# Will this change to a Trainium2 kernel pass its check?

The kernel runs 3 model parts in a row (fnetb, mingru, cerebras) on the 8 cores of one Trainium2 chip. It is written with Tile and Bass and kept as a source tree under src/, which a build step joins into one file. The check builds it, runs it in the instruction-level simulator with the race detector on, and compares the outputs with a reference. The source before the change passes.

## The change

~~~diff
--- a/src/cerebras/heads.py
+++ b/src/cerebras/heads.py
@@ -1,14 +1,13 @@
 from concourse import mybir
 from src.common import ring
 from src.common.ready import nudge
-from src.common.tick import wait, waits
+from src.common.tick import wait
 from src.cerebras.config import Q_BIAS
 IDENTITY = mybir.ActivationFunctionType.Identity
 def of_head(ap, i):
     return ap.rearrange("p (b h) -> p h b", h=3)[:, i]
 def query(core, ready):
     c, mem, order = core, core.mem, list(ready)
-    waits(c.PE, c.second_read)
     w = c.stream.use(*(f"cq{k}" for k in range(3)))
     for i in range(3):
         for k in order:
--- a/src/cerebras/mix.py
+++ b/src/cerebras/mix.py
@@ -1,23 +1,25 @@
 from src.common.tick import wait, waits
-def new(core, spread, valued):
+def new(core, spread):
     c, mem = core, core.mem
     wait(c.PE, c.dve, spread)
-    wait(c.PE, c.act, valued)
+    wait(c.PE, c.act, c.valued)
     for i in range(3):
         to = c.bank[1][:, 0:192].rearrange("p (b h) -> p h b", h=3)[:, i]
         ins = c.PE.matmul(to, lhsT=mem["new_v"][:, 128 * i : 128 * i + 128], rhs=mem["spread"][:, i, :], start=False, stop=i == 2, skip_group_check=True)
     return ins
-def cached(core, ready, add_new):
+def whole(core, ready, spread, receive):
     c, mem, out = core, core.mem, core.bank[1]
     order = [(i, half) for half in (0, 1) for i in (0, 1, 2)] + [(i, half) for i in range(3, 16) for half in (0, 1)]
     for i, half in order:
+        if (i, half) == (10, 0):
+            receive()
         wait(c.PE, c.dve, ready[half])
         waits(c.PE, c.stream.placed[f"value{i}"])
         for q in range(3 * i, 3 * i + 3):
             for s in (2 * half, 2 * half + 1):
                 lhsT, rhs = mem["values"][:, q, 128 * s : 128 * s + 128], mem["weights_t"][:, s, 4 * q : 4 * q + 4]
                 c.PE.matmul(out[:, 4 * q : 4 * q + 4], lhsT=lhsT, rhs=rhs, start=q == s == 0, stop=False, skip_group_check=True)
-    ins = add_new()
+    ins = new(c, spread)
     c.marks["mixed"] = c.pe, c.pe.by(ins)
     wait(c.DVE, *c.pe.now)
     v = c.dve.by(c.DVE.tensor_copy(mem["mix_t"][:], out[:, 0:192]))
--- a/src/cerebras/out.py
+++ b/src/cerebras/out.py
@@ -7,7 +7,7 @@
     wait(c.PE, c.pool, c.sliced)
     c.PE.matmul(out, lhsT=mem["ident"][:], rhs=mem["x_slice"][:], start=True, stop=False)
     c.PE.matmul(out, lhsT=mem["ones"][:], rhs=mem["o_bias"][:], start=False, stop=False)
-    warm(c, 40)
+    warm(c, 12)
     wait(c.PE, *c.links.mix.now)
     for head in range(12):
         g, i = divmod(head, 3)
--- a/src/cerebras/pair.py
+++ b/src/cerebras/pair.py
@@ -11,7 +11,6 @@
     wait(c.DVE, c.pe, k)
     piece = c.bank[3][:, 0:384].rearrange("p (i t) -> p i t", i=3)[:, :, 64:128]
     v = c.dve.by(c.DVE.tensor_copy(mem["k_out"][:].rearrange("p (i t) -> p i t", i=3), piece))
-    wait(c.POOL, *c.links.pair[4].now)
     wait(c.POOL, c.dve, v)
     c.links.to_pair(c.links.keys, c.links.sent, mem["k_in"][:], mem["k_out"][:])
     c.holds(c.dve, mem["k_out"], c.bank[3])
@@ -46,5 +45,5 @@
     ring.done(c, 4, c.act)
     c.holds(c.pe, *c.names("ident", "v_in"), c.bank[4])
     c.holds(c.act, mem["new_v"])
-    return c.act.n
+    c.valued = c.act.n
 
--- a/src/cerebras/plan.py
+++ b/src/cerebras/plan.py
@@ -4,8 +4,8 @@
     "quarter": ("const", 6624, (128, 192), BF),
     "flipped_keys": ("keys", 0, (128, 192, 128), BF), "values": ("values", 0, (128, 48, 512), BF),
     "row_in": ("act", 16896, (128, 768), BF), "rows_in": ("act", 23040, (128, 768), BF), "stat_in": ("act", 39584, (128, 8), F32),
-    "h_half": ("act", 6144, (128, 6, 128), BF), "gained": ("act", 7680, (128, 384), F32), "k_out": ("act", 9216, (128, 192), BF),
-    "k_in": ("act", 9600, (128, 192), BF), "v_out": ("act", 9984, (128, 384), BF), "v_in": ("act", 10752, (64, 384), BF),
+    "h_half": ("act", 10240, (128, 6, 128), BF), "gained": ("act", 1536, (128, 384), F32), "k_out": ("act", 11776, (128, 192), BF),
+    "k_in": ("act", 18432, (128, 192), BF), "v_out": ("act", 23040, (128, 384), BF), "v_in": ("act", 21696, (64, 384), BF),
     "all_mix": ("act", 26112, (128, 8, 192), BF),
     "all_x": ("act", 18432, (128, 8, 102), F32), "x_sent": ("act", 29600, (128, 102), F32), "h_t": ("act", 3072, (128, 12, 64), BF), "q_t": ("act", 4608, (128, 192), BF),
     "k_t": ("act", 4992, (128, 192), BF), "qk": ("act", 5376, (128, 192), F32), "new_v": ("act", 36608, (64, 384), BF),
--- a/src/common/shared.py
+++ b/src/common/shared.py
@@ -4,7 +4,7 @@
     "send": ("act", 12288, (128, 768), BF), "rows": ("act", 13824, (128, 768), BF), "keep": ("act", 15360, (128, 768), BF),
     **{f"recv{e}": ("act", 16896 + 1536 * e, (128, 768), BF) for e in range(4)},
     "stat": ("act", 39424, (128, 8), F32), "raw": ("act", 39456, (128, 12), F32), "spare": ("act", 39520, (128, 8), F32),
-    "recv4": ("act", 19968, (128, 768), BF), "own": ("act", 38528, (128, 2, 128), BF),
+    "recv4": ("act", 33120, (128, 768), BF), "own": ("act", 38528, (128, 2, 128), BF),
     "square_sums": ("act", 39552, (128, 2), F32), "diag": ("act", 13824, (128, 128), BF),
 }
 
--- a/src/plan.py
+++ b/src/plan.py
@@ -28,8 +28,8 @@
     rows.insert(rows.index(down[3]), lambda: core.stream.keep(DEEP))
     deep, shallow = (lambda: core.stream.keep(DEEP)), (lambda: core.stream.keep(DEPTH))
     rows += [*gates[1:3], shallow, *gates[3:], *keys(2, 4), *y, *o, *keys(4, 7), deep, *gated[:2], *early(0, 2), *keys(7, 10), *gated[2:], shallow]
-    rows += [*gated_down, *early(2, 4), deep, *early(4, 8), *keys(10, 14), shallow, *keys(14, 16), *later(8, 12), ("block sent",), *heads[:2], ("rows sent",)]
-    rows += [*heads[2:], *later(12, 16), *dense[:4]]
-    rows += [("mixed",), lambda: core.stream.cut_at(SHORT), *dense[4:7], ("summed",), *dense[7:9], lambda: core.stream.cut_at(RUN), *dense[9:]]
+    rows += [*keys(10, 14), *gated_down, deep, *early(2, 8), shallow, *keys(14, 16), *later(8, 12), ("block sent",), *heads[:2], ("rows sent",)]
+    rows += [*heads[2:], *later(12, 16), *dense[:7]]
+    rows += [("mixed",), lambda: core.stream.cut_at(SHORT), *dense[7:9], ("summed",), lambda: core.stream.cut_at(RUN), *dense[9:]]
     core.stream.list(rows)
 
--- a/src/schedule.py
+++ b/src/schedule.py
@@ -137,19 +137,20 @@
     summed = sums.receive(c, 3)
     rows = c.mem["rows"]
     a, d = sums.copy(c, 0, rows, [n for _, n in summed])
-    c.second = blocks.product(c, 1, counts)
+    c.gated = counts
     wait(c.POOL, *c.links.cast.now)
     wait(c.POOL, c.act, a)
     wait(c.POOL, c.dve, d)
     row_in, stat_in = c.mem["row_in"], c.mem["stat_in"][:, 0:4]
     own, other = (lambda t: lambda r: t[64 * (r % 2) : 64 * (r % 2) + 64]), (lambda t: lambda r: t[64 - 64 * (r % 2) : 128 - 64 * (r % 2)])
-    c.marks["rows sent"] = c.pool, c.links.fan_out(c.links.rows, (row_in[0:64], own(rows[:])))
+    c.links.fan_out(c.links.rows, (row_in[0:64], own(rows[:])))
+    c.marks["rows sent"] = c.pool, c.links.fan_out(c.links.others, (row_in[64:128], other(rows[:])))
     c.stream.pump()
     counted = norm.stats(c, [rows[:, 0:384], rows[:, 384:768]], cerebras.EPS, True, [(c.act, a), (c.dve, d)], quick=True)
     wait(c.POOL, *counted[1])
     stat = c.mem["stat"][:, 0:4]
-    v = c.links.fan_out(c.links.stats, (stat_in[0:64], own(stat)), await_=(c.links.rows, c.links.stats))
-    c.links.fan_out(c.links.others, (row_in[64:128], other(rows[:])), (stat_in[64:128], other(stat)))
+    c.links.fan_out(c.links.stats, (stat_in[0:64], own(stat)))
+    v = c.links.fan_out(c.links.others, (stat_in[64:128], other(stat)), await_=(c.links.rows, c.links.stats))
     c.holds(c.pool, *c.names("rows", "row_in", "stat", "stat_in"))
     c.holds(c.dve, rows)
     return v
@@ -166,8 +167,6 @@
     assert c.keys.n == BANKS
     c.stream.pump()
     normalized = intake.normalize(c, [(c.pool, arrived)], slice(0, 64))
-    a, d = sums.send(c, 4, c.second)
-    c.second_read = [(c.act, a), (c.dve, d)]
     warm(c, 24)
     ready = intake.flip(c, normalized)
     normalized = intake.normalize(c, [c.links.others.now], slice(64, 128))
@@ -177,9 +176,8 @@
     preload(c, F.Exp)
     scores.cached(c, c.keys, q, 0, 48)
     k = heads.key(c, half)
+    pair.send_key(c, k)
     residual(c)
-    pair.send_key(c, k)
-    blocks.second(c)
     scores.cached(c, c.keys, q, 48, 160)
     multiplied = scores.multiply(c, q, pair.receive_key(c))
     scored = scores.cached(c, c.keys, q, 160, 192)
@@ -189,12 +187,15 @@
     shared = lambda: pair.send_value(c, heads.value(c))
     d, a, spread = weights.rows(c, scored, new, shared)
     ready = weights.columns(c, d, a)
-    mixed = mix.cached(c, ready, lambda: mix.new(c, spread, pair.receive_value(c)))
+    mixed = mix.whole(c, ready, spread, lambda: pair.receive_value(c))
     preload(c, F.Sqrt)
     mix.exchange(c, mixed)
     c.stream.pump()
+    a, d = sums.send(c, 4, blocks.product(c, 1, c.gated))
+    c.second_read = [(c.act, a), (c.dve, d)]
 def dense_part(c):
     output.exchange(c, output.project(c))
+    blocks.second(c)
     c.stream.pump()
     c.holds(c.pool, *c.parts[0])
     wait(c.POOL, *c.dve.now)
~~~

## Review

The diff moves sums.send(c, 4) and blocks.second past the mixing in src/schedule.py, drops waits, and moves recv4, k_in, v_in, k_out, v_out, h_half and gained. Starting from the hunk at line 137 of src/schedule.py: what order do the sends, receives, products and collectives have before and after it, and which calls hold tiles?

~~~text
$ cat -n src/schedule.py | sed -n '128,207p'
128	    counts = gated.up(c, mem["xt0"], ready)
129	    preload(c, F.Sqrt)
130	    c.stream.pump()
131	    sums.send(c, 3, blocks.product(c, 0, counts), s=0)
132	    c.marks["block sent"] = c.sum_sent
133	    c.stream.pump()
134	    c.keys.flip("adadadada")
135	    return counts
136	def hand_over(c, counts):
137	    summed = sums.receive(c, 3)
138	    rows = c.mem["rows"]
139	    a, d = sums.copy(c, 0, rows, [n for _, n in summed])
140	    c.second = blocks.product(c, 1, counts)
141	    wait(c.POOL, *c.links.cast.now)
142	    wait(c.POOL, c.act, a)
143	    wait(c.POOL, c.dve, d)
144	    row_in, stat_in = c.mem["row_in"], c.mem["stat_in"][:, 0:4]
145	    own, other = (lambda t: lambda r: t[64 * (r % 2) : 64 * (r % 2) + 64]), (lambda t: lambda r: t[64 - 64 * (r % 2) : 128 - 64 * (r % 2)])
146	    c.marks["rows sent"] = c.pool, c.links.fan_out(c.links.rows, (row_in[0:64], own(rows[:])))
147	    c.stream.pump()
148	    counted = norm.stats(c, [rows[:, 0:384], rows[:, 384:768]], cerebras.EPS, True, [(c.act, a), (c.dve, d)], quick=True)
149	    wait(c.POOL, *counted[1])
150	    stat = c.mem["stat"][:, 0:4]
151	    v = c.links.fan_out(c.links.stats, (stat_in[0:64], own(stat)), await_=(c.links.rows, c.links.stats))
152	    c.links.fan_out(c.links.others, (row_in[64:128], other(rows[:])), (stat_in[64:128], other(stat)))
153	    c.holds(c.pool, *c.names("rows", "row_in", "stat", "stat_in"))
154	    c.holds(c.dve, rows)
155	    return v
156	def residual(c):
157	    x_slice, row_in = c.mem["x_slice"], c.mem["row_in"]
158	    wait(c.POOL, *c.links.others.now)
159	    columns = lambda r, i: row_in[64 * i : 64 * i + 64, 192 * (r % 4) : 192 * (r % 4) + 192]
160	    c.sliced = c.links.put_in_order(c.links.slices, lambda h: x_slice[64 * h : 64 * h + 64, :], columns)
161	    c.holds(c.pool, row_in, x_slice)
162	def attention(c, arrived):
163	    mem = c.mem
164	    c.stream.pump()
165	    c.keys.flip("adadadada")
166	    assert c.keys.n == BANKS
167	    c.stream.pump()
168	    normalized = intake.normalize(c, [(c.pool, arrived)], slice(0, 64))
169	    a, d = sums.send(c, 4, c.second)
170	    c.second_read = [(c.act, a), (c.dve, d)]
171	    warm(c, 24)
172	    ready = intake.flip(c, normalized)
173	    normalized = intake.normalize(c, [c.links.others.now], slice(64, 128))
174	    warm(c, 6)
175	    q = heads.query(c, ready)
176	    half = intake.flip_others(c, normalized)
177	    preload(c, F.Exp)
178	    scores.cached(c, c.keys, q, 0, 48)
179	    k = heads.key(c, half)
180	    residual(c)
181	    pair.send_key(c, k)
182	    blocks.second(c)
183	    scores.cached(c, c.keys, q, 48, 160)
184	    multiplied = scores.multiply(c, q, pair.receive_key(c))
185	    scored = scores.cached(c, c.keys, q, 160, 192)
186	    new = scores.new(c, multiplied)
187	    c.stream.pump()
188	    scored = scores.copy(c, scored)
189	    shared = lambda: pair.send_value(c, heads.value(c))
190	    d, a, spread = weights.rows(c, scored, new, shared)
191	    ready = weights.columns(c, d, a)
192	    mixed = mix.cached(c, ready, lambda: mix.new(c, spread, pair.receive_value(c)))
193	    preload(c, F.Sqrt)
194	    mix.exchange(c, mixed)
195	    c.stream.pump()
196	def dense_part(c):
197	    output.exchange(c, output.project(c))
198	    c.stream.pump()
199	    c.holds(c.pool, *c.parts[0])
200	    wait(c.POOL, *c.dve.now)
201	    send_rows(c, 1, lambda r: c.mem["keep" if r % 2 else "rows"][:])
202	    warm(c, 90)
203	    ready = widen.flip(c, widen.normalize(c))
204	    preload(c, F.Gelu_apprx_tanh)
205	    warm(c, 12)
206	    dense.exchange(c, dense.shares(c, ready))
207	    c.holds(c.pool, *c.parts[1])
~~~

Lines 146 to 152 and 169 to 182 of src/schedule.py gave the old order: rows, stats, others, block 4 sent during attention. From fan_out, sums.send, blocks.product, blocks.second, send_key and second_read in the diff: in which files are these defined, and who uses second_read, links.others, recv4 and the moved tiles?

~~~text
$ grep -rnE 'def fan_out|def put_in_order|def to_pair|def holds|def second|def product|def send|def receive|def names|second_read|second_sent|links\.others|recv4|"recv|c\.gated|parts\b|cut_at|def warm|block_sent|sum_sent' src
src/schedule.py:20:    c.parts = [[c.nc.dram_tensor(f"gather{i}{n}", [256, 768], BF) for n in range(4)] for i in (0, 1)]
src/schedule.py:28:    stores = [(wide(outs[i][256 * n : 256 * n + 256, :]), wide(part[:, :])) for i, parts in enumerate(c.parts) for n, part in enumerate(parts)]
src/schedule.py:36:def send_rows(c, i, mine):
src/schedule.py:37:    v = c.links.to_root(i, lambda r: c.parts[i][r // 2][128 * (r % 2) : 128 * (r % 2) + 128, :], mine)
src/schedule.py:39:    c.holds(c.pool, *c.names("keep", "rows"), *c.parts[i])
src/schedule.py:132:    c.marks["block sent"] = c.sum_sent
src/schedule.py:152:    c.links.fan_out(c.links.others, (row_in[64:128], other(rows[:])), (stat_in[64:128], other(stat)))
src/schedule.py:158:    wait(c.POOL, *c.links.others.now)
src/schedule.py:170:    c.second_read = [(c.act, a), (c.dve, d)]
src/schedule.py:173:    normalized = intake.normalize(c, [c.links.others.now], slice(64, 128))
src/schedule.py:199:    c.holds(c.pool, *c.parts[0])
src/schedule.py:207:    c.holds(c.pool, *c.parts[1])
src/common/sums.py:2:def product(core, s, terms):
src/common/sums.py:21:def send(core, e, counts, s=1):
src/common/sums.py:22:    c, out, into = core, core.mem["send"], core.mem[f"recv{e}"]
src/common/sums.py:28:    c.sum_sent = c.pool, c.links.to_pair(c.links.pair[e], c.links.sent, into[:], out[:])
src/common/sums.py:31:def receive(core, e):
src/common/sums.py:32:    c, counts, came = core, [], core.mem[f"recv{e}"]
src/common/core.py:29:    def holds(self, tick, *tensors):
src/common/core.py:32:    def names(self, *names):
src/common/stream.py:40:    def cut_at(self, run):
src/common/shared.py:5:    **{f"recv{e}": ("act", 16896 + 1536 * e, (128, 768), BF) for e in range(4)},
src/common/shared.py:7:    "recv4": ("act", 19968, (128, 768), BF), "own": ("act", 38528, (128, 2, 128), BF),
src/common/exchange.py:30:    def to_pair(self, arrived, read, theirs, mine):
src/common/exchange.py:69:    def fan_out(self, arrived, *pieces, await_=()):
src/common/exchange.py:71:        def send(arm, rank):
src/common/exchange.py:79:    def put_in_order(self, arrived, theirs, mine):
src/common/ready.py:2:def warm(core, n):
src/fnetb/down.py:2:def product(core, s, xt, ready):
src/fnetb/columns.py:2:def product(core, s, ready):
src/plan.py:33:    rows += [("mixed",), lambda: core.stream.cut_at(SHORT), *dense[4:7], ("summed",), *dense[7:9], lambda: core.stream.cut_at(RUN), *dense[9:]]
src/mingru/scan.py:4:def products(core, slot, f, decay):
src/mingru/blocks.py:11:def product(core, b, counts):
src/mingru/blocks.py:23:def second(core):
src/mingru/blocks.py:26:    waits(c.DVE, c.second_read)
src/mingru/blocks.py:27:    c.dve.by(c.DVE.tensor_tensor(mem["keep"][:], mem["send"][:], mem["recv4"][:], op=ADD))
src/mingru/blocks.py:28:    c.holds(c.dve, *c.names("keep", "send", "recv4"))
src/mingru/out.py:2:def product(core, s, name, chunks, ready, bias=None):
src/mingru/carry.py:30:def receive(core):
src/cerebras/heads.py:11:    waits(c.PE, c.second_read)
(44 lines in all)
~~~

The list gave definitions in src/common/exchange.py (lines 30, 69, 79), src/common/sums.py and src/mingru/blocks.py, and named second_read readers at src/cerebras/heads.py 11 and src/mingru/blocks.py 26. From fan_out and to_pair in that list: how do these functions increment and read their counts, and what does the split of links.others alter for the waits?

~~~text
$ cat -n src/common/exchange.py | sed -n '1,80p'
1	from concourse.libnrt import PhysicalAddress
2	from concourse.replica_groups import get_dma_mask_from_physical, logical_to_physical_core_id
3	from src.common.tick import Tick, wait
4	ARMS = 128
5	def route(arm, rank):
6	    there = PhysicalAddress.from_phys(logical_to_physical_core_id(arm.logical - arm.logical % 8 + rank))
7	    return dict(pid=there.pnc, routing_id=there.rid, dma_engine_mask=get_dma_mask_from_physical(arm.pa.phys, there.phys))
8	def engines(to):
9	    return bin(to["dma_engine_mask"]).count("1")
10	def share_out(arm, rank):
11	    to, narrow = route(arm, rank), min(route(arm, r)["dma_engine_mask"] for r in range(8))
12	    if to["dma_engine_mask"] != narrow:
13	        to["dma_engine_mask"] &= ~narrow
14	    assert engines(to) == 8, to
15	    return to
16	class Links:
17	    def __init__(self, core):
18	        tick = lambda name: Tick(core.tc, name, fresh=True)
19	        self.core = core
20	        self.sent, self.lent, self.cast, self.read = (tick(n) for n in ("sent", "lent", "cast", "read"))
21	        self.pair, self.shared = ([tick(f"{n}{e}") for e in range(k)] for n, k in (("pair", 5), ("shared", 3)))
22	        self.ends, self.mix, self.x = (tick(n) for n in ("ends_in", "mix_in", "x_in"))
23	        self.shares = tick("shares_in")
24	        self.rows, self.stats, self.slices = (tick(n) for n in ("rows_in", "stats_in", "slices_in"))
25	        self.others, self.keys, self.news = (tick(n) for n in ("others_in", "keys_in", "news_in"))
26	        self.hello = tick("hello")
27	        self.root = [tick(f"root{i}") for i in range(3)]
28	        self.reads = dict.fromkeys(range(8), 0)
29	        self.waited = dict.fromkeys(range(8), 0)
30	    def to_pair(self, arrived, read, theirs, mine):
31	        c = self.core
32	        for arm in c.POOL.switch_core_id(n=ARMS):
33	            c.POOL.remote_dma(theirs, mine, arrived.sem, read.sem, **route(arm, arm.logical % 8 ^ 1))
34	        arrived.arrives(16)
35	        read.arrives(16)
36	        return c.pool.by(c.POOL.nop())
37	    def gather(self, arrived, theirs, mine, settle=True, pattern="R p f -> S p R f"):
38	        c, G = self.core, self.core.POOL
39	        G.remote_dma_broadcast_einops(theirs, mine, arrived.sem, self.cast.sem, repeat=pattern)
40	        self.cast.arrives(G.remote_dma_broadcast_local_sem_inc)
41	        arrived.arrives(16)
42	        if settle:
43	            wait(G, *self.cast.now)
44	        c.pool.by(G.nop())
45	    def deal(self, arrived, theirs, mine):
46	        c, G = self.core, self.core.POOL
47	        G.remote_dma_broadcast_einops(theirs, mine, arrived.sem, self.cast.sem, rearrange="R p (S f) -> S p R f")
48	        self.cast.arrives(G.remote_dma_broadcast_local_sem_inc)
49	        arrived.arrives(16)
50	        wait(G, *self.cast.now)
51	        c.pool.by(G.nop())
52	    def arms(self, send, landed=None, settle=True):
53	        c, after = self.core, dict(self.reads)
54	        for arm in c.POOL.switch_core_id(n=ARMS):
55	            rank = arm.logical % 8
56	            after[rank] = self.reads[rank] + send(arm, rank)
57	            if landed:
58	                if settle and after[rank] > self.waited[rank]:
59	                    c.POOL.wait_ge(self.read.sem, after[rank])
60	                landed(rank)
61	        self.reads = after
62	        if landed and settle:
63	            self.waited = dict(after)
64	        return c.pool.by(c.POOL.nop())
65	    def transfer(self, arm, rank, arrived, theirs, mine, by=route):
66	        to = by(arm, rank)
67	        self.core.POOL.remote_dma(theirs, mine, arrived.sem, self.read.sem, **to)
68	        return engines(to)
69	    def fan_out(self, arrived, *pieces, await_=()):
70	        G, transfer = self.core.POOL, self.transfer
71	        def send(arm, rank):
72	            to = range(rank, 8, 2) if rank < 2 else ()
73	            return sum(transfer(arm, r, arrived, theirs, mine(r), share_out) for theirs, mine in pieces for r in to)
74	        def landed(rank):
75	            for tick in await_:
76	                G.wait_ge(tick.sem, 8)
77	        arrived.arrives(8 * len(pieces))
78	        return self.arms(send, landed if await_ else None, settle=False)
79	    def put_in_order(self, arrived, theirs, mine):
80	        send = lambda arm, rank: sum(self.transfer(arm, rank, arrived, theirs(rank % 2 ^ i), mine(rank, i)) for i in (0, 1))
~~~

Lines 69 to 78 of src/common/exchange.py showed that each piece adds 8 to its count and that await_ waits 8 for rows and stats, so two one-piece sends reach the 16 of the old two-piece send. From the offset hunk of src/cerebras/plan.py: which bytes of act does each Cerebras tile hold, and how many bytes does each of the moved tiles take?

~~~text
$ cat -n src/cerebras/plan.py | sed -n '1,40p'
1	from src.common.arena import BF, F32
2	TENSORS = {
3	    "v_bias": ("const", 5440, (1, 384), BF), "o_bias": ("const", 6208, (1, 192), BF), "ones32": ("const", 6592, (128, 1), F32),
4	    "quarter": ("const", 6624, (128, 192), BF),
5	    "flipped_keys": ("keys", 0, (128, 192, 128), BF), "values": ("values", 0, (128, 48, 512), BF),
6	    "row_in": ("act", 16896, (128, 768), BF), "rows_in": ("act", 23040, (128, 768), BF), "stat_in": ("act", 39584, (128, 8), F32),
7	    "h_half": ("act", 6144, (128, 6, 128), BF), "gained": ("act", 7680, (128, 384), F32), "k_out": ("act", 9216, (128, 192), BF),
8	    "k_in": ("act", 9600, (128, 192), BF), "v_out": ("act", 9984, (128, 384), BF), "v_in": ("act", 10752, (64, 384), BF),
9	    "all_mix": ("act", 26112, (128, 8, 192), BF),
10	    "all_x": ("act", 18432, (128, 8, 102), F32), "x_sent": ("act", 29600, (128, 102), F32), "h_t": ("act", 3072, (128, 12, 64), BF), "q_t": ("act", 4608, (128, 192), BF),
11	    "k_t": ("act", 4992, (128, 192), BF), "qk": ("act", 5376, (128, 192), F32), "new_v": ("act", 36608, (64, 384), BF),
12	    "spread": ("act", 37376, (64, 3, 64), BF), "scores": ("act", 0, (128, 192), F32), "weights": ("act", 768, (64, 384), BF),
13	    "fourfold": ("act", 23040, (64, 3, 4, 128), BF), "weights_t": ("act", 34656, (128, 4, 192), BF), "mix_t": ("act", 36192, (128, 192), BF),
14	    "x_own": ("act", 37760, (128, 192), F32), "end_bias": ("act", 30368, (1, 192), BF),
15	    "x_slice": ("act", 30752, (128, 192), BF), "peak": ("act", 31136, (64, 16), F32), "y_own": ("act", 31200, (128, 192), BF),
16	    "wide_rows": ("act", 31584, (128, 1536), BF), "h2_t": ("act", 0, (128, 12, 128), BF), "hidden3": ("act", 3072, (128, 6, 128), BF),
17	    "shares": ("act", 6144, (128, 1536), BF), "came": ("act", 9216, (128, 8, 192), BF),
18	}
19	def by_fours(source):
20	    return source.rearrange("b h s e -> (b h s e)").rearrange("(q p x) -> p q x", p=128, x=512)
21	def keys(ins, first, last):
22	    source = by_fours(ins["cerebras_k_past"])
23	    return [(f"key{i}", source[:, 3 * i : 3 * i + 3, :], (128, 3, 512), 2) for i in range(first, last)]
24	def values(ins, tensor, first, last, key):
25	    source = by_fours(ins["cerebras_v_past"])
26	    return [(f"value{i}", source[:, 3 * i : 3 * i + 3, :], tensor, tensor[:, 3 * i : 3 * i + 3, :], key) for i in range(first, last)]
27	def heads(ins):
28	    chunks = lambda name, c: ins[f"cerebras_w_{name}"].rearrange("(k c p) d -> k p c d", p=128, c=c)
29	    return [(f"c{n}{k}", chunks(n, 2 * u)[k], (128, 2 * u, 384), u) for n, u in (("q", 2), ("k", 1), ("v", 1)) for k in range(3)]
30	def dense(ins):
31	    up = ins["cerebras_w_up"].rearrange("(k c p) d -> k p c d", p=128, c=2)
32	    down = ins["cerebras_w_down"]
33	    rows = [("co", ins["cerebras_w_o"].rearrange("(c p) d -> p c d", p=128), (128, 12, 192), 3)]
34	    return rows + [(f"cu{k}", up[k], (128, 2, 768), 2) for k in range(6)] + [(f"cd{k}", down[128 * k : 128 * k + 128, :], (128, 1536), 2) for k in range(6)]
~~~

The offset hunk of src/common/shared.py moves recv4 to byte 33120 of act while the same line leaves own at 38528. From that hunk: which tiles anywhere in src/ are placed in act, at which offsets and shapes, so that the new places of recv4, k_in, v_in, k_out, v_out, h_half and gained can be compared with them?

~~~text
$ grep -rnE '"act",' src
src/common/core.py:11:        self.pe, self.act, self.dve, self.pool = (Tick(tc, n) for n in ("pe", "act", "dve", "pool"))
src/common/shared.py:3:    "xt0": ("act", 0, (128, 2, 6, 128), BF), "xt1": ("act", 3072, (128, 2, 6, 128), BF), "hidden": ("act", 6144, (128, 12, 256), BF),
src/common/shared.py:4:    "send": ("act", 12288, (128, 768), BF), "rows": ("act", 13824, (128, 768), BF), "keep": ("act", 15360, (128, 768), BF),
src/common/shared.py:5:    **{f"recv{e}": ("act", 16896 + 1536 * e, (128, 768), BF) for e in range(4)},
src/common/shared.py:6:    "stat": ("act", 39424, (128, 8), F32), "raw": ("act", 39456, (128, 12), F32), "spare": ("act", 39520, (128, 8), F32),
src/common/shared.py:7:    "recv4": ("act", 19968, (128, 768), BF), "own": ("act", 38528, (128, 2, 128), BF),
src/common/shared.py:8:    "square_sums": ("act", 39552, (128, 2), F32), "diag": ("act", 13824, (128, 128), BF),
src/fnetb/plan.py:7:    "wide": ("values", LATER + 9216, (128, 768), F32), "gain_row": ("act", 23040, (1, 768), BF), "bias_row": ("act", 24576, (1, 768), BF),
src/mingru/plan.py:10:    "step_t": ("act", 35680, (12, 128), F32), "steps_t": ("act", 31584, (96, 2, 128), F32), "picked": ("act", 32608, (96, 128), F32), "opened": ("act", 3072, (128, 2, 256), BF),
src/cerebras/plan.py:6:    "row_in": ("act", 16896, (128, 768), BF), "rows_in": ("act", 23040, (128, 768), BF), "stat_in": ("act", 39584, (128, 8), F32),
src/cerebras/plan.py:7:    "h_half": ("act", 6144, (128, 6, 128), BF), "gained": ("act", 7680, (128, 384), F32), "k_out": ("act", 9216, (128, 192), BF),
src/cerebras/plan.py:8:    "k_in": ("act", 9600, (128, 192), BF), "v_out": ("act", 9984, (128, 384), BF), "v_in": ("act", 10752, (64, 384), BF),
src/cerebras/plan.py:9:    "all_mix": ("act", 26112, (128, 8, 192), BF),
src/cerebras/plan.py:10:    "all_x": ("act", 18432, (128, 8, 102), F32), "x_sent": ("act", 29600, (128, 102), F32), "h_t": ("act", 3072, (128, 12, 64), BF), "q_t": ("act", 4608, (128, 192), BF),
src/cerebras/plan.py:11:    "k_t": ("act", 4992, (128, 192), BF), "qk": ("act", 5376, (128, 192), F32), "new_v": ("act", 36608, (64, 384), BF),
src/cerebras/plan.py:12:    "spread": ("act", 37376, (64, 3, 64), BF), "scores": ("act", 0, (128, 192), F32), "weights": ("act", 768, (64, 384), BF),
src/cerebras/plan.py:13:    "fourfold": ("act", 23040, (64, 3, 4, 128), BF), "weights_t": ("act", 34656, (128, 4, 192), BF), "mix_t": ("act", 36192, (128, 192), BF),
src/cerebras/plan.py:14:    "x_own": ("act", 37760, (128, 192), F32), "end_bias": ("act", 30368, (1, 192), BF),
src/cerebras/plan.py:15:    "x_slice": ("act", 30752, (128, 192), BF), "peak": ("act", 31136, (64, 16), F32), "y_own": ("act", 31200, (128, 192), BF),
src/cerebras/plan.py:16:    "wide_rows": ("act", 31584, (128, 1536), BF), "h2_t": ("act", 0, (128, 12, 128), BF), "hidden3": ("act", 3072, (128, 6, 128), BF),
src/cerebras/plan.py:17:    "shares": ("act", 6144, (128, 1536), BF), "came": ("act", 9216, (128, 8, 192), BF),
~~~

The act list gave hidden at 6144 with shape 128 by 12 by 256, so its 6144 bytes end at 12288, and the new h_half at 10240 and k_out at 11776 fall inside these bytes. Following blocks.product from line 140 of src/schedule.py: which tile and which columns does the second product read, in which bank, and who waits for it?

~~~text
$ cat -n src/mingru/blocks.py | sed -n '1,40p'
1	from concourse import bass, mybir
2	from src.common import sums
3	from src.common.tick import wait, waits
4	ADD = mybir.AluOpType.add
5	def mark_own(core):
6	    c, own, ident = core, core.mem["own"], core.mem["ident"]
7	    v = c.dve.by(c.DVE.memset(own[:], 0.0))
8	    wait(c.DVE, c.dve, v)
9	    c.dve.by(c.DVE.tensor_copy(own[:].rearrange("p b t -> p (b t)")[:, bass.ds(c.slots[0][0], 128)], ident[:]))
10	    c.holds(c.dve, own, ident)
11	def product(core, b, counts):
12	    c, mem = core, core.mem
13	    w, terms = c.stream.use(*(f"md{k}" for k in range(4))), []
14	    for f in range(8):
15	        rhs = lambda h, f=f: w[f // 2][:, f % 2, 384 * h : 384 * h + 384]
16	        terms.append((mem["hidden"][:, f, 128 * b : 128 * b + 128], rhs, (c.dve, counts[f // 2, 1])))
17	    terms.append((mem["own"][:, b, :], lambda h: mem["keep"][:, 384 * h : 384 * h + 384], c.owned))
18	    done = sums.product(c, b, terms)
19	    c.holds(c.pe, *c.names("hidden", "own", "keep"))
20	    if b:
21	        c.stream.free(*(f"md{k}" for k in range(4)))
22	    return done
23	def second(core):
24	    c, mem = core, core.mem
25	    wait(c.DVE, *c.links.pair[4].now)
26	    waits(c.DVE, c.second_read)
27	    c.dve.by(c.DVE.tensor_tensor(mem["keep"][:], mem["send"][:], mem["recv4"][:], op=ADD))
28	    c.holds(c.dve, *c.names("keep", "send", "recv4"))
~~~

Line 16 of src/mingru/blocks.py reads hidden chunks 0 to 7, so 6144 plus 8 times 512 gives 10240, the first byte of the new h_half; line 21 frees md0 to md3 after the second product. Following sums.product, called there, and sums.send: which banks, engines and queue waits do the two now-late steps use?

~~~text
$ cat -n src/common/sums.py | sed -n '1,60p'
1	from src.common.tick import wait
2	def product(core, s, terms):
3	    c, counts = core, []
4	    for h in (0, 1):
5	        for i, (lhsT, rhs, ready) in enumerate(terms):
6	            if ready:
7	                wait(c.PE, *ready)
8	            ins = c.PE.matmul(c.bank[2 * s + h][:, 0:384], lhsT=lhsT, rhs=rhs(h), start=i == 0, stop=i == len(terms) - 1)
9	        counts.append(c.pe.by(ins))
10	    c.holds(c.pe, c.bank[2 * s], c.bank[2 * s + 1])
11	    return counts
12	def copy(core, s, out, counts):
13	    c = core
14	    wait(c.ACT, c.pe, counts[0])
15	    a = c.act.by(c.ACT.copy(out[:, 0:384], c.bank[2 * s][:, 0:384]))
16	    wait(c.DVE, c.pe, counts[1])
17	    d = c.dve.by(c.DVE.tensor_copy(out[:, 384:768], c.bank[2 * s + 1][:, 0:384]))
18	    c.holds(c.act, out, c.bank[2 * s])
19	    c.holds(c.dve, out, c.bank[2 * s + 1])
20	    return a, d
21	def send(core, e, counts, s=1):
22	    c, out, into = core, core.mem["send"], core.mem[f"recv{e}"]
23	    for eng in (c.ACT, c.DVE):
24	        wait(eng, *c.links.sent.now)
25	    a, d = copy(c, s, out, counts)
26	    wait(c.POOL, c.act, a)
27	    wait(c.POOL, c.dve, d)
28	    c.sum_sent = c.pool, c.links.to_pair(c.links.pair[e], c.links.sent, into[:], out[:])
29	    c.holds(c.pool, into, out)
30	    return a, d
31	def receive(core, e):
32	    c, counts, came = core, [], core.mem[f"recv{e}"]
33	    wait(c.PE, *c.links.pair[e].now)
34	    for h in (0, 1):
35	        ins = c.PE.matmul(c.bank[h][:, 0:384], lhsT=c.mem["ident"][:], rhs=came[:, 384 * h : 384 * h + 384], start=False, stop=True, skip_group_check=True)
36	        counts.append((c.pe, c.pe.by(ins)))
37	    c.holds(c.pe, came, c.mem["ident"], c.bank[0], c.bank[1])
38	    return counts
39	def share(core, e, xt, ready):
40	    c = core
41	    for tick, n in ready:
42	        wait(c.POOL, tick, n)
43	    c.links.to_pair(c.links.shared[e], c.links.lent, xt[:, 1], xt[:, 0])
44	    c.holds(c.pool, xt)
45	    return [ready, [c.links.shared[e].now]]
~~~

Lines 8, 15 and 17 of src/common/sums.py put the second product in banks 2 and 3, and lines 26 to 28 send it from the Pool after both copies; the ring slots of md0 to md3 remain the doubt. Following c.holds, c.mem, c.marks and c.bank: how does src/common/core.py place tiles, release them and guard a late tile against an earlier one?

~~~text
$ cat -n src/common/core.py | sed -n '1,70p'
1	from src.common.arena import Arena
2	from src.common.columns import Columns
3	from src.common.exchange import Links
4	from src.common.stream import Stream
5	from src.common.tick import Tick
6	class Core:
7	    def __init__(self, tc, ins, outs):
8	        self.tc, self.nc, self.ins, self.outs = tc, tc.nc, ins, outs
9	        nc = tc.nc
10	        self.PE, self.ACT, self.DVE, self.POOL, self.SP = nc.tensor, nc.scalar, nc.vector, nc.gpsimd, nc.sync
11	        self.pe, self.act, self.dve, self.pool = (Tick(tc, n) for n in ("pe", "act", "dve", "pool"))
12	        self.first, self.early, self.small, self.last = (Tick(tc, n) for n in ("first", "early", "small", "last"))
13	        self.table = [Tick(tc, f"table{i}") for i in range(7)]
14	        self.mem = Arena(nc)
15	        self.bank = self.mem.banks
16	        self.columns = Columns(self)
17	        self.stream = Stream(self)
18	        self.links = Links(self)
19	        self.listed = [self.pe, self.act, self.dve, self.pool, self.first, self.early, self.small, self.last]
20	        self.listed += self.table + self.stream.ticks
21	        self.together = [self.first, self.early, self.small, self.last, *self.table]
22	        self.free = {}
23	        self.marks = {}
24	        self.evacuated = [[] for _ in range(8)]
25	        self.kept = 0
26	        self.held = {}
27	    def section(self, name):
28	        return Section(self, name)
29	    def holds(self, tick, *tensors):
30	        assert tick.n > tick.base, tick.name
31	        self.held.update({(id(t), tick.name): (tick, tick.n, t) for t in tensors})
32	    def names(self, *names):
33	        return [self.mem[n] for n in names]
34	class Section:
35	    def __init__(self, core, name):
36	        self.core, self.name = core, name
37	    def __enter__(self):
38	        c = self.core
39	        for t in c.listed:
40	            t.base, t.seen = t.n, {}
41	        self.done, c.held = {}, {}
42	        self.ctx = c.tc.tile_critical(name=self.name, done=self.done)
43	        return self.ctx.__enter__()
44	    def __exit__(self, *error):
45	        c = self.core
46	        for tick, n, t in c.held.values():
47	            n = tick.n if tick in c.together else n
48	            self.done.setdefault((tick.sem, n - tick.base), []).append(t[:])
49	        for t in c.listed:
50	            if t.n > t.base:
51	                self.done.setdefault((t.sem, t.n - t.base), [])
52	        return self.ctx.__exit__(*error)
~~~

Lines 29 to 52 of src/common/core.py showed that holds only feeds the release at a section's end, so offsets inside a section depend on explicit waits. From the moved tiles and banks 2 and 3: who in src/cerebras touches fourfold, v_out, v_in, k_in, wide_rows, shares, came and those banks, and with which waits beside them?

~~~text
$ grep -rnE '\["(fourfold|v_out|v_in|k_in|wide_rows|came|shares|gained|h_half)"\]|bank\[([^01])|links\.(sent|pair|x|shares|news|keys)\b|def (rows|columns|exchange|project)' src/cerebras
src/cerebras/mix.py:27:def exchange(core, mixed):
src/cerebras/mix.py:29:    waits(c.POOL, [c.links.sent.now, c.links.lent.now])
src/cerebras/intake.py:23:            ins = c.PE.matmul(c.bank[h][:, 64 * i : 64 * i + 64], lhsT=mem["rows_in"][0:64, at : at + 128], rhs=mem["ident"][0:64, 0:64], start=True, stop=True)
src/cerebras/intake.py:29:                ins = gained(c, h, mem["h_t"][:, j, :], c.bank[h][:, 64 * i : 64 * i + 64], c.columns.col(GAIN, j), c.columns.col(BIAS, j))
src/cerebras/intake.py:31:        c.holds(tick, mem["h_t"], c.bank[h], mem["cols"])
src/cerebras/intake.py:35:    c, mem, out, bank = core, core.mem, core.mem["h_half"], core.bank[0][:, 0:384].rearrange("p (i t) -> p i t", i=6)
src/cerebras/intake.py:39:        ins = c.PE.matmul(bank[:, i, :], lhsT=mem["rows_in"][64:128, 128 * i : 128 * i + 128], rhs=mem["ident"][64:128, 64:128], start=True, stop=True)
src/cerebras/intake.py:45:    scaled = mem["gained"][:].rearrange("p (i t) -> p i t", i=6)
src/cerebras/widen.py:7:    c, mem, x, rows = core, core.mem, core.mem["all_x"], core.mem["wide_rows"]
src/cerebras/widen.py:9:        wait(eng, *c.links.x.now)
src/cerebras/widen.py:26:            ins = c.PE.matmul(c.bank[j][:, 128 * i : 128 * i + 128], lhsT=mem["wide_rows"][:, at : at + 128], rhs=mem["ident"][:], start=True, stop=True)
src/cerebras/widen.py:33:            ins = gained(c, j >= 2, mem["h2_t"][:, k, :], c.bank[j][:, 128 * i : 128 * i + 128], c.columns.col(MLP_GAIN, k), c.columns.col(MLP_BIAS, k))
src/cerebras/widen.py:35:        c.holds(tick, mem["h2_t"], mem["cols"], c.bank[j])
src/cerebras/dense.py:12:        ins = c.PE.matmul(bank[:, 0:128], lhsT=w[:, k % 2, 128 * f : 128 * f + 128], rhs=mem["h2_t"][:, k, :], start=first, stop=last)
src/cerebras/dense.py:16:    c.act.by(c.ACT.activation(mem["hidden3"][:, f, :], bank[:, 0:128], GELU, bias=c.columns.col(UP_BIAS, f), scale=1.0))
src/cerebras/dense.py:24:        ins = c.PE.matmul(c.bank[b][:, 0:384], lhsT=c.mem["hidden3"][:, f, :], rhs=w[:, 384 * b : 384 * b + 384], start=f == 0, stop=f == 5, skip_group_check=True)
src/cerebras/dense.py:40:def exchange(core, counts):
src/cerebras/dense.py:41:    c, out = core, core.mem["shares"]
src/cerebras/dense.py:45:        to, bank = out[:, 384 * b : 384 * b + 384], c.bank[b]
src/cerebras/dense.py:46:        tick.by(eng.tensor_copy(to, bank[:, 0:384]) if b % 2 else eng.copy(to, bank[:, 0:384]))
src/cerebras/dense.py:50:    c.links.deal(c.links.shares, c.mem["came"][:], out[:])
src/cerebras/dense.py:51:    c.holds(c.pool, out, c.mem["came"])
src/cerebras/dense.py:54:    out = bank[:, 0:192]
src/cerebras/dense.py:57:    wait(c.PE, *c.links.shares.now)
src/cerebras/dense.py:59:        ins = c.PE.matmul(out, lhsT=mem["ident"][:], rhs=mem["came"][:, r, :], start=False, stop=r == 7)
src/cerebras/finish.py:7:    v = c.dve.by(c.DVE.tensor_tensor(mem["y_own"][:], c.bank[4][:, 0:192], mem["x_own"][:], op=A.add))
src/cerebras/finish.py:10:    c.holds(c.dve, *c.names("x_own", "y_own"), c.bank[4])
src/cerebras/weights.py:7:def rows(core, scored, new, meanwhile):
src/cerebras/weights.py:12:        ins = c.PE.transpose(c.bank[3][0:64, 128 * i : 128 * i + 128], lhsT, mem["ident32"][:])
src/cerebras/weights.py:15:    r = softmax.exponentials(c, c.bank[3][0:64, 0:384], c.bank[2][0:64, 0:3], mem["weights"], peak, ready, SCALE)
src/cerebras/weights.py:19:    out, source = mem["fourfold"], mem["weights"][:].rearrange("p (i s n) -> p i s n", i=3, s=4)
src/cerebras/weights.py:31:    c.holds(c.pe, *c.names("scores", "ident32"), c.bank[3])
src/cerebras/weights.py:32:    c.holds(c.act, mem["weights"], peak, out, c.bank[3])
src/cerebras/weights.py:33:    c.holds(c.dve, mem["weights"], peak, out, *c.names("spread", "ident"), c.bank[2], c.bank[3])
src/cerebras/weights.py:35:def columns(core, d, a):
src/cerebras/weights.py:40:    for half, bank in enumerate((c.bank[0], c.bank[3])):
src/cerebras/weights.py:43:                to = bank[:, 192 * s : 192 * s + 192].rearrange("p (b h) -> p h b", h=3)[:, i]
src/cerebras/weights.py:44:                ins = c.PE.matmul(to, lhsT=mem["fourfold"][:, i, 2 * half + s, :], rhs=mem["ident"][0:64, 0:64], start=True, stop=True)
src/cerebras/weights.py:47:        counts.append(c.dve.by(c.DVE.tensor_tensor(out, bank[:, 0:384].rearrange("p (s f) -> p s f", s=2), mask, op=A.mult)))
src/cerebras/weights.py:48:    c.holds(c.pe, *c.names("fourfold", "ident"), c.bank[0], c.bank[3])
(73 lines in all)
~~~

The lines printed showed fourfold named in weights.rows, wide_rows in widen.py line 7, and only links.x as the wait seen at line 9; pair.py and out.py fell beyond the 40 printed. From the shared bytes of v_out with fourfold and of recv4 with wide_rows: which partitions and waits stand at the writes, and which bank does the projection take?

~~~text
$ grep -rnE 'mem\["v_(out|in)"\]|mem\["k_in"\]|wait\(eng|waits?\(c\.ACT|[^a-z_]rows\[|^ +out = |mem, (out|x).*=|meanwhile\(|eng\.|to_pair' src/cerebras
src/cerebras/mix.py:11:    c, mem, out = core, core.mem, core.bank[1]
src/cerebras/intake.py:10:    a = c.act.by(c.ACT.activation(rows[:, 512:768], x[:, 512:768], IDENTITY, bias=st[:, 3:4], scale=st[:, 2:3]))
src/cerebras/intake.py:11:    d = c.dve.by(c.DVE.tensor_scalar(rows[:, 0:512], x[:, 0:512], st[:, 0:1], st[:, 2:3], op0=A.subtract, op1=A.mult))
src/cerebras/intake.py:26:        wait(eng, c.pe, flipped[h])
src/cerebras/intake.py:35:    c, mem, out, bank = core, core.mem, core.mem["h_half"], core.bank[0][:, 0:384].rearrange("p (i t) -> p i t", i=6)
src/cerebras/widen.py:7:    c, mem, x, rows = core, core.mem, core.mem["all_x"], core.mem["wide_rows"]
src/cerebras/widen.py:9:        wait(eng, *c.links.x.now)
src/cerebras/widen.py:11:    wait(c.ACT, *ready[1])
src/cerebras/widen.py:15:        to = rows[:, 384 * j : 384 * j + 384].rearrange("p (r d) -> p r d", r=2)
src/cerebras/widen.py:30:        wait(eng, c.pe, flipped[j])
src/cerebras/dense.py:15:    wait(c.ACT, c.pe, c.pe.by(ins))
src/cerebras/dense.py:44:        wait(eng, c.pe, counts[b])
src/cerebras/dense.py:46:        tick.by(eng.tensor_copy(to, bank[:, 0:384]) if b % 2 else eng.copy(to, bank[:, 0:384]))
src/cerebras/dense.py:54:    out = bank[:, 0:192]
src/cerebras/weights.py:16:    meanwhile()
src/cerebras/weights.py:18:    wait(c.ACT, c.dve, r)
src/cerebras/weights.py:46:        out = mem["weights_t"][:, 2 * half : 2 * half + 2, :]
src/cerebras/heads.py:20:    wait(c.ACT, c.pe, c.pe.by(ins))
src/cerebras/heads.py:41:    c, mem, out = core, core.mem, ring.take(core, 4)[:, 0:384]
src/cerebras/out.py:5:    c, mem, out = core, core.mem, core.bank[0][:, 0:192]
src/cerebras/out.py:21:    c, mem, x = core, core.mem, core.mem["x_sent"]
src/cerebras/out.py:22:    out = c.bank[0][:, 0:192]
src/cerebras/pair.py:16:    c.links.to_pair(c.links.keys, c.links.sent, mem["k_in"][:], mem["k_out"][:])
src/cerebras/pair.py:23:    v = c.pe.by(c.PE.matmul(own(c.bank[3]), lhsT=mem["ident"][:], rhs=mem["k_in"][:].rearrange("p (i t) -> p i t", i=3), start=False, stop=True, skip_group_check=True))
src/cerebras/pair.py:33:    wait(c.ACT, c.pe, v)
src/cerebras/pair.py:34:    a = c.act.by(c.ACT.copy(mem["v_out"][64:128, :], c.bank[4][64:128, 0:384]))
src/cerebras/pair.py:36:    c.links.to_pair(c.links.news, c.links.sent, mem["v_in"][:], mem["v_out"][64:128, :])
src/cerebras/pair.py:37:    c.holds(c.act, mem["v_out"], c.bank[4])
src/cerebras/pair.py:40:    c, mem, out = core, core.mem, core.bank[4][0:64, 0:384]
src/cerebras/pair.py:43:    v = c.pe.by(c.PE.matmul(out, lhsT=mem["ident"][0:64, 0:64], rhs=mem["v_in"][:], start=False, stop=True, skip_group_check=True))
src/cerebras/pair.py:44:    wait(c.ACT, c.pe, v)
src/cerebras/keys.py:9:        out = c.mem["flipped_keys"][:]
src/cerebras/keys.py:22:            wait(eng, c.pe, v)
src/cerebras/keys.py:24:            tick.by(eng.copy(piece, bank[:]) if letter == "a" else eng.tensor_copy(piece, bank[:]))
~~~

Lines 34 and 36 of pair.py use only partitions 64 to 127 of v_out, fourfold has 64 partitions, and out.py lines 5 and 22 name bank 0, which the second product does not use. From md0 to md3 now held past heads and dense rows: how does src/common/stream.py hand out slots, order loads and stop at a mark?

~~~text
$ cat -n src/common/stream.py | sed -n '1,80p'
1	from src.common.arena import REGION
2	from src.common.tick import Tick, wait, waits
3	UNIT, UNITS, DEPTH, DEEP = 1536, REGION["ring"][1] // 1536, 6, 9
4	RUN, SHORT = 1536, 512
5	PART = 2048
6	def cut(out, source, most):
7	    shape = out.shape
8	    n, d = (1, shape[1]) if len(shape) == 2 else shape[1:]
9	    run = most if 2 * d > most else None
10	    if len(shape) == 2:
11	        k = -(-2 * d // PART)
12	        return [(out[:, i * d // k : (i + 1) * d // k], source[:, i * d // k : (i + 1) * d // k], run) for i in range(k)]
13	    if run:
14	        return [(out[:, i, :], source[:, i, :], run) for i in range(n)]
15	    step = -(-n // -(-2 * n * d // PART))
16	    return [(out[:, i : min(i + step, n), :], source[:, i : min(i + step, n), :], None) for i in range(0, n, step)]
17	class Load:
18	    def __init__(self, name, source, shape, units, at):
19	        self.name, self.source, self.shape, self.units, self.at = name, source, shape, units, at
20	        self.tensor, self.landed, self.freed = None, [], None
21	class Stream:
22	    def __init__(self, core):
23	        self.core, self.ticks = core, [Tick(core.tc, f"load{i}") for i in range(DEEP)]
24	        self.rows, self.loads, self.by_name, self.next, self.head, self.issued = [], [], {}, 0, 0, 0
25	        self.flown, self.run, self.depth = [], RUN, DEPTH
26	        self.placed = {}
27	    def list(self, rows):
28	        for row in rows:
29	            if callable(row) or len(row) != 4:
30	                self.rows.append(row)
31	                continue
32	            name, source, shape, units = row
33	            if self.head % UNITS + units > UNITS:
34	                self.head += UNITS - self.head % UNITS
35	            load = Load(name, source, shape, units, self.head)
36	            self.head += units
37	            self.rows.append(load)
38	            self.loads.append(load)
39	            self.by_name[name] = load
40	    def cut_at(self, run):
41	        self.run = run
42	    def keep(self, depth):
43	        self.depth = depth
44	    def pump(self):
45	        while self.next < len(self.rows) and self.write(self.rows[self.next]):
46	            self.next += 1
47	    def write(self, row):
48	        c = self.core
49	        if isinstance(row, Load):
50	            return self.ring_load(row)
51	        if callable(row):
52	            row()
53	            return True
54	        if len(row) == 1:
55	            if row[0] in c.marks:
56	                wait(c.SP, *c.marks[row[0]])
57	            return row[0] in c.marks
58	        if row[4] not in c.free:
59	            return False
60	        self.placed[row[0]] = self.fly(row[3], row[1], row[2], c.free[row[4]])
61	        return True
62	    def fly(self, out, source, tensor, free):
63	        c, raised = self.core, []
64	        for to, piece, run in cut(out, source, self.run):
65	            tick = self.ticks[len(self.flown) % DEEP]
66	            if len(self.flown) >= self.depth:
67	                wait(c.SP, *self.flown[-self.depth])
68	            waits(c.SP, free)
69	            self.flown.append((tick, tick.by(c.SP.dma_start(out=to, in_=piece, max_dma_last_dim=run), 16)))
70	            raised.append(self.flown[-1])
71	            c.holds(tick, tensor)
72	        return raised
73	    def ring_load(self, load):
74	        c, i = self.core, self.issued
75	        over = [x for x in self.loads[:i] if x.at < load.at + load.units - UNITS and x.at + x.units > load.at - UNITS]
76	        if any(x.freed is None for x in over):
77	            return False
78	        load.tensor = c.mem.place(load.name, "ring", load.at % UNITS * UNIT, load.shape)
79	        load.landed = self.fly(load.tensor[:], load.source, load.tensor, [(c.pe, max(x.freed for x in over))] if over else [])
80	        self.issued += 1
~~~

Lines 33 to 36 and 75 to 79 of stream.py fix slots at listing time and refuse a load whose wrapped slot is unfreed, so md0 to md3 can hold back a load UNITS later and, by lines 45 and 46, the rows behind it; the region size was not shown. From REGION in line 1: how many ring units are there, and does Arena treat hidden and h_half, which share bytes 10240 to 11776, as one slot?

~~~text
$ cat -n src/common/arena.py | sed -n '1,70p'
1	from concourse import mybir
2	BF, F32 = mybir.dt.bfloat16, mybir.dt.float32
3	REGION = {"const": (0, 7168), "keys": (7168, 49152), "values": (56320, 49152), "ring": (105472, 67584), "act": (173056, 39744)}
4	END = 212800
5	class Arena:
6	    def __init__(self, nc):
7	        self.nc, self.base = nc, -(-nc.sbuf_base // 32) * 32
8	        nc.alloc_sbuf_tensor("arena", [128, END], mybir.dt.uint8)
9	        self.banks = [nc.alloc_psum_tensor(f"bank{i}", [128, 512], F32) for i in range(8)]
10	        self.at = {}
11	    def place(self, name, region, offset, shape, dtype=BF):
12	        start, size = REGION[region]
13	        n = 2 if dtype == BF else 4
14	        for d in shape[1:]:
15	            n *= d
16	        assert offset + n <= size, (name, offset + n, size)
17	        assert offset % 32 == 0, name
18	        t = self.nc.alloc_sbuf_tensor_at(name, list(shape), dtype, offset=self.base + start + offset)
19	        self.at[name] = t
20	        return t
21	    def plan(self, table):
22	        for name, row in table.items():
23	            self.place(name, *row)
24	    def __getitem__(self, name):
25	        return self.at[name]
~~~

REGION gives a ring of 67584 / 1536 = 44 units, and Arena places plain tensors at fixed bytes, so hidden and h_half are not one slot. Bytes, banks and the others count look closed; open is the count links.sent, whose printed wait at mix.py line 29 now precedes the block 4 send. Does the changed kernel end with that increment unordered?

## Verdict

1. The change moves the second product and sums.send(c, 4) behind mix.exchange and blocks.second into dense_part, splits links.others, and moves tiles.
2. Bytes: blocks.py line 16 reads hidden chunks 0 to 7, ending at 6144 + 8*512 = 10240, where h_half begins. v_out uses partitions 64 to 127 (pair.py 34, 36); fourfold has 64 partitions. recv4 ends at 33120 + 1536 = 34656, inside wide_rows; blocks.second reads it on DVE, and widen.py line 11 makes ACT wait for ready[1], likely a later DVE count.
3. Counts: fan_out adds 8 per piece, so others still reaches 16 before its waits.
4. Banks: the late product uses 2 and 3 (sums.py 8); mixing uses 1 and the projection 0. Readers of 2 and 3 likely finish before mixing.
5. Ring: 44 units; md0 to md3 stay longer, but a load is refused only when its wrapped slot is unfreed. A stall is unlikely; the unit counts of md were not read.
6. Heaviest risk: to_pair makes the block 4 DMA add 16 to links.sent. Before, mix.py line 29 made Pool wait for sent and lent after that send. Now that wait covers the sends issued before it, and the block 4 send is no longer one of them. The section exit (core.py 44 to 52) lists held ticks, not sent, and the printed dense lines show no wait on it. The last increment is likely unordered with the clear at the end. The clear itself was not read, so this stays open and weighs most.

Forecast: semaphore race.

## The check

~~~text
tile_stack_fnetb_mingru_cerebras.py: 53 modules, 1888 lines
E   concourse.bass_interp.WorkerRaceCondition: Worker process crashed during simulation: 2 (exit code 1), 3 (exit code 1), 4 (exit code 1), 5 (exit code 1), 6 (exit code 1), 7 (exit code 1), 8 (exit code 1)
E   Worker 2 raised bass_rust.SemaphoreRace: Pool (I-11877) clears semaphore 125:sent from 112 to 0 but is not ordered after these increments of it, which may then land after it:
E     Pool (I-8280) (incremented it to 112)
E   (The other workers' errors are in this exception's `raised`, and on stderr.)
1 failed
~~~

## Finding the cause

The run answered the question: on worker 2 the Pool clears semaphore 125:sent from 112 while the Pool increment that reaches 112 is not ordered with it. Following dense.exchange in dense_part of src/schedule.py: which wait of the Pool stands in src/cerebras/dense.py lines 36 to 66, and where can a wait for links.sent go without holding up earlier work?

~~~text
$ cat -n src/cerebras/dense.py | sed -n '36,66p'
36	    c.stream.free(*(f"{n}{k}" for n in ("cu", "cd") for k in range(6)))
37	    c.holds(c.pe, *c.names("h2_t", "hidden3"), *c.bank)
38	    c.holds(c.act, *c.names("hidden3", "cols"))
39	    return counts
40	def exchange(core, counts):
41	    c, out = core, core.mem["shares"]
42	    for b in range(4):
43	        eng, tick = ((c.ACT, c.act), (c.DVE, c.dve))[b % 2]
44	        wait(eng, c.pe, counts[b])
45	        to, bank = out[:, 384 * b : 384 * b + 384], c.bank[b]
46	        tick.by(eng.tensor_copy(to, bank[:, 0:384]) if b % 2 else eng.copy(to, bank[:, 0:384]))
47	        c.holds(tick, out, bank)
48	    wait(c.POOL, *c.act.now)
49	    wait(c.POOL, *c.dve.now)
50	    c.links.deal(c.links.shares, c.mem["came"][:], out[:])
51	    c.holds(c.pool, out, c.mem["came"])
52	def total(core):
53	    c, mem, bank = core, core.mem, ring.take(core, 4)
54	    out = bank[:, 0:192]
55	    wait(c.PE, *c.last.now)
56	    c.PE.matmul(out, lhsT=mem["ones"][:], rhs=mem["end_bias"][:], start=True, stop=False)
57	    wait(c.PE, *c.links.shares.now)
58	    for r in range(8):
59	        ins = c.PE.matmul(out, lhsT=mem["ident"][:], rhs=mem["came"][:, r, :], start=False, stop=r == 7)
60	    c.holds(c.pe, *c.names("ones", "end_bias", "ident", "came"), bank)
61	    return c.pe.by(ins)
~~~

Lines 40 to 51 of the printed lines concern dense.exchange and its Pool instructions. From the semaphore named in the message, sent: which lines of the whole of src/ wait for links.sent or links.lent, so that a missing wait behind the block 4 send is seen from the complete list?

~~~text
$ grep -rnE 'links\.(sent|lent)|\.sent\b|\.lent\b' src
src/common/sums.py:24:        wait(eng, *c.links.sent.now)
src/common/sums.py:28:    c.sum_sent = c.pool, c.links.to_pair(c.links.pair[e], c.links.sent, into[:], out[:])
src/common/sums.py:43:    c.links.to_pair(c.links.shared[e], c.links.lent, xt[:, 1], xt[:, 0])
src/common/flip.py:21:        wait(eng, *c.links.lent.now)
src/common/exchange.py:20:        self.sent, self.lent, self.cast, self.read = (tick(n) for n in ("sent", "lent", "cast", "read"))
src/cerebras/mix.py:31:    waits(c.POOL, [c.links.sent.now, c.links.lent.now])
src/cerebras/pair.py:15:    c.links.to_pair(c.links.keys, c.links.sent, mem["k_in"][:], mem["k_out"][:])
src/cerebras/pair.py:35:    c.links.to_pair(c.links.news, c.links.sent, mem["v_in"][:], mem["v_out"][64:128, :])
~~~

The lines show that dense.exchange waits on the Pool for act and dve, not for sent, and the grep of src/ lists waits for links.sent at sums.py 24 and mix.py 31 only, both ahead of the block 4 send. Does a Pool wait for links.sent before the deal of dense.exchange order the clear after the last increment?

The message names semaphore 125:sent: the Pool clears it from 112 without being ordered after the increment to 112. links.sent is raised by to_pair at sums.py 28, pair.py 15 and pair.py 35: five blocks, the key and the value make 7 sends, and 7 * 16 = 112. Waits for it stand at sums.py 24, ahead of each block's copy, and at mix.py 31. Before the change block 4 left during attention, so this Pool wait, then at mix.py 29, waited for all seven sends. The last hunk of src/schedule.py puts sums.send(c, 4, ...) behind mix.exchange, so mix.py 31 and sums.py 24 now reach only 96. No line of the complete list waits for the last 16, and the clear at the end can precede them.

~~~diff
--- a/src/cerebras/dense.py
+++ b/src/cerebras/dense.py
@@ -47,6 +47,7 @@
         c.holds(tick, out, bank)
     wait(c.POOL, *c.act.now)
     wait(c.POOL, *c.dve.now)
+    wait(c.POOL, *c.links.sent.now)
     c.links.deal(c.links.shares, c.mem["came"][:], out[:])
     c.holds(c.pool, out, c.mem["came"])
 def total(core):
~~~

The check likely passes: the Pool waits for 112 on links.sent ahead of its clear, late enough that the block 4 send has likely finished reading, and the late send keeps its place. A second unordered semaphore hidden behind the first message is the remaining risk.

~~~text
tile_stack_fnetb_mingru_cerebras.py: 53 modules, 1889 lines
Relative error of output 0 in the simulator: 3.646e-03
Relative error of output 1 in the simulator: 6.559e-03
Relative error of output 2 in the simulator: 7.595e-03
1 passed
~~~

## Why

Before the change, `attention` called `sums.send(c, 4, c.second)` ahead of `mix.exchange`, whose Pool wait for `links.sent` (then `src/cerebras/mix.py` line 29) covered all seven sends: five blocks, the key and the value, 7 * 16 = 112. The change put the block 4 send behind `mix.exchange`. The waits for `links.sent`, at `sums.py` line 24 and now `mix.py` line 31, then reached at most 96. The run raised `SemaphoreRace`: the Pool clears `125:sent` from 112 without being ordered after the increment to 112. Adding only `wait(c.POOL, *c.links.sent.now)` before the deal in `dense.exchange`, with the late send kept, made the check pass. In these runs, the kernel passed where a Pool wait for `links.sent` followed the last send that raises it, and failed where none did.

Read before the verdict: src/schedule.py:128-207, src/common/exchange.py:1-80, src/cerebras/plan.py:1-40, src/mingru/blocks.py:1-40, src/common/sums.py:1-60, src/common/core.py:1-70, src/common/stream.py:1-80, src/common/arena.py:1-70.
